# Will this change to a Trainium2 kernel pass its check?

The kernel runs 3 model parts in a row (pythia1b, helium, granmoe) on the 8 cores of one Trainium2 chip. It is written with Tile and Bass and kept as a source tree under src/, which a build step joins into one file. The check builds it, runs it in the instruction-level simulator with the race detector on, and compares the outputs with a reference. The source before the change passes.

## The change

~~~diff
--- a/src/common/rows.py
+++ b/src/common/rows.py
@@ -1,21 +1,21 @@
 from src.common import evacuate, transpose
 from src.common.names import P
 Q = 96
-def turn_one(k, s, own, tensors, *marks):
+def turn_one(k, s, own, tensors, *marks, engine=None):
     bank = k.banks.next(s)
     done = transpose.into(k, bank, [(bank.b[0:Q, P * t:P * (t + 1)], own[:, Q * t:Q * (t + 1)]) for t in range(2)], P, *marks)
     for t, rows in enumerate(tensors):
-        s.frees(evacuate.copy(k, k.nc.vector, bank, done, rows[:, 0], bank.b[0:Q, P * t:P * (t + 1)]), rows)
+        s.frees(evacuate.copy(k, engine or k.nc.vector, bank, done, rows[:, 0], bank.b[0:Q, P * t:P * (t + 1)]), rows)
     s.frees(done, own)
 def send_one(k, tensors):
     k.x.send_home([rows[:] for rows in tensors], lambda r: [(rows[:, r], rows[:, 0]) for rows in tensors])
-def turn(k, s, own, which, rows, out, *marks):
+def turn(k, s, own, which, rows, out, *marks, engine=None):
     nc, n = k.nc, len(which)
     bank = k.banks.next(s)
     pairs = [(bank.b[0:Q, P * (n * t + i):P * (n * t + i + 1)], own[j][:, Q * t:Q * (t + 1)]) for t in range(2) for i, j in enumerate(which)]
     done = transpose.into(k, bank, pairs, P, *marks)
     src = bank.b[0:Q, 0:2 * P * n].rearrange("p (t f) -> p t f", t=2)
-    there = evacuate.copy(k, nc.vector, bank, done, out, src)
+    there = evacuate.copy(k, engine or nc.vector, bank, done, out, src)
     s.frees(done, *(own[j] for j in which))
     s.frees(there, rows)
 def send(k, dst, src):
--- a/src/helium/fold.py
+++ b/src/helium/fold.py
@@ -1,5 +1,6 @@
 from src.common import evacuate, fold
 from src.common.names import ALU
+from src.common.order import wait
 from src.helium.config import ROWS
 def last_rows(k, s):
     p, nc, acc = k.he, k.nc, k.he.acc24
@@ -16,6 +17,15 @@
     s.frees(done, p.recv[j])
     s.frees(there, p.own[j], row)
     return there
+def tile_on_dve(k, s, j):
+    p, nc, acc, row = k.he, k.nc, k.py.acc[0], k.py.own[1][j]
+    wait(nc.vector, k.mark.get("acc"))
+    first, m = fold.parts_on_dve(k, acc, p.recv[j])
+    m = k.dve.up(nc.vector.tensor_tensor(out=acc[:, 0, :], in0=acc[:, 0, :], in1=acc[:, 1, :], op=ALU.add), after=m)
+    k.mark["acc"] = there = k.dve.up(nc.vector.tensor_tensor(out=p.own[j][:], in0=acc[:, 0, :], in1=row[:], op=ALU.add), after=m)
+    s.frees(first, p.recv[j])
+    s.frees(there, p.own[j], row, acc)
+    return there
 def arrived(k, s):
     p = k.he
     s.frees(k.pool.up(k.nc.gpsimd.tensor_copy(out=p.seen[:], in_=p.recv[1][0:1, 0, 0:16])), p.seen, p.recv[1])
--- a/src/schedule.py
+++ b/src/schedule.py
@@ -21,7 +21,7 @@
     with tc.manual_schedule():
         setup.early(k)
         first_loads(k)
-        k.x = Exchange(k, [t[:] for t in targets] + [t[:, :, :, :] for t in (k.py.late_rows, k.he.all_rows)], 17)
+        k.x = Exchange(k, [t[:] for t in targets] + [t[:, :, :, :] for t in (k.py.late_rows, k.he.all_rows)], 18)
         first_rows(k)
         attention_and_late_rows(k)
         late_exchange(k)
@@ -79,7 +79,9 @@
         down.grid(k, s, LATE, EVEN)
     k.x.scatter_parts(p.recv[LATE][0][:], p.part[LATE][0][:])
     with Section(k) as s:
-        down.tiles(k, s, LATE, ODD)
+        wait(k.nc.sync, down.tiles(k, s, LATE, ODD[:1]))
+        k.stream.run(s, granmoe_load.cache(k, "v"), 2)
+        down.tiles(k, s, LATE, ODD[1:])
     k.x.scatter_parts(p.recv[LATE][1][:], p.part[LATE][1][:])
 def late_exchange(k):
     p = k.py
@@ -146,38 +148,41 @@
     scalar = k.nc.scalar
     with Section(k) as s:
         scalar.preload_act_table(ACT.Sqrt)
-        turned = keys.pairs(k, s, range(6))
-        early = fold.tile_on_dve(k, s, EARLY, 0)
+        turned = keys.pairs(k, s, range(4))
         helium_fold.last_rows(k, s)
-        turned += keys.pairs(k, s, range(6, 12))
-        rows.turn_one(k, s, p.own[EARLY][0], p.first_rows, early)
+        turned += keys.pairs(k, s, range(4, 12))
     k.x.send(k.gr.y1[:], he.own24[:], repeat="R p t -> S p R t")
     with Section(k) as s:
         helium_down.tiles(k, s, range(9, 16, 2))
     k.x.scatter_parts(he.recv[1][:], he.part[1][:])
-    rows.send_one(k, p.first_rows)
-    with Section(k) as s:
-        down.tiles(k, s, EARLY, ODD[4:5], scalar)
+    with Section(k) as s:
         h, squared = granmoe_norm.rows(k, s)
-        wait(k.nc.sync, h)
-        k.stream.run(s, granmoe_load.cache(k, "v"))
         root = granmoe_norm.root(k, s, squared)
         there = granmoe_project.emit(k, s, h, root)
-        down.tiles(k, s, EARLY, ODD[5:6], scalar)
+        down.tiles(k, s, EARLY, ODD[4:5], scalar)
         new, marks = granmoe_project.turn(k, s, there)
-        down.tiles(k, s, EARLY, ODD[6:], scalar)
+        early = fold.tile_on_dve(k, s, EARLY, 0)
+        folded = helium_fold.tile_on_dve(k, s, 0)
+        down.tiles(k, s, EARLY, ODD[5:], scalar)
+        rows.turn_one(k, s, p.own[EARLY][0], p.first_rows, early, engine=scalar)
         helium_fold.arrived(k, s)
+    rows.send_one(k, p.first_rows)
     k.x.scatter_parts(p.recv[EARLY][1][:], p.part[EARLY][1][:])
+    with Section(k) as s:
+        there = granmoe_scores.emit(k, s, turned, *marks)
+        rows.turn(k, s, he.own, (0,), he.rows, he.rows[:, :, 0, 0:128], folded, engine=scalar)
+    rows.send(k, he.all_rows[:, :, :, 0:128], he.rows[:, :, :, 0:128])
+    with Section(k) as s:
+        folded = helium_fold.tile(k, s, 1)
+        there = granmoe_mix.turn(k, s, there)
+        wait(k.nc.sync, there)
+        rows.turn(k, s, he.own, (1,), he.rows, he.rows[:, :, 0, 128:256], folded, engine=scalar)
+    rows.send(k, he.all_rows[:, :, :, 128:256], he.rows[:, :, :, 128:256])
     rows.store(k, [ENG.SP], [*rows.both(k.nc.sync, p.rows[LATE], p.late_rows, out[0][192:384, :]),
                             *rows.half(k.nc.sync, [t[:] for t in p.first_rows], out[0][0:192, :], 0)])
     with Section(k) as s:
-        there = granmoe_scores.emit(k, s, turned, *marks)
-        folded = [helium_fold.tile(k, s, j) for j in range(2)]
-        there = granmoe_mix.turn(k, s, there)
-        rows.turn(k, s, he.own, (0, 1), he.rows, he.rows[:, :, 0], *folded)
         there = granmoe_mix.values(k, s, [there, new])
         output.project(k, s, there)
-    rows.send(k, he.all_rows, he.rows)
     output.send(k)
     with Section(k) as s:
         folded = fold.tile(k, s, EARLY, 1)
@@ -186,7 +191,7 @@
 def ends(k):
     p = k.py
     with Section(k) as s:
-        warm.fill(k, s, 50)
+        warm.fill(k, s, 16)
         output.finish(k, s)
     k.nc.scalar.dma_start(out=k.outs[2][:, :], in_=k.gr.rows[:])
     seen(k)
~~~

## Review

The diff moves loads, folds, sends and stores in src/schedule.py and adds tile_on_dve to src/helium/fold.py. What does src/schedule.py look like before the change, in its order of sections and sends?

~~~text
$ cat -n src/schedule.py | sed -n '1,80p'
1	from src.common import rows, setup, warm
2	from src.common.exchange import Exchange
3	from src.common.kernel import Kernel
4	from src.common.names import ACT, ENG
5	from src.common.order import Section, wait
6	from src.granmoe import keys, load as granmoe_load, mix as granmoe_mix, norm as granmoe_norm, output, project as granmoe_project
7	from src.granmoe import rotation, scores as granmoe_scores
8	from src.granmoe.plan import Plan as GranmoePlan
9	from src.helium import down as helium_down, fold as helium_fold, gate, load as helium_load, norm as helium_norm
10	from src.helium.config import LAST
11	from src.helium.plan import Plan as HeliumPlan
12	from src.pythia1b import down, fold, load, mix, norm, project, scores, tables, up
13	from src.pythia1b.config import EARLY, LATE
14	from src.pythia1b.plan import Plan as PythiaPlan
15	EVEN, ODD = range(0, 16, 2), range(1, 16, 2)
16	def run(tc, ins, outs):
17	    k = Kernel(tc, ins, outs)
18	    setup.place(k)
19	    k.py, k.he, k.gr = PythiaPlan(k), HeliumPlan(k), GranmoePlan(k)
20	    targets = [*k.py.recv[LATE], *k.py.recv[EARLY], *k.py.y, k.gr.y1, *k.he.recv, k.he.recv24, k.gr.recv, *k.py.first_rows, k.py.rows[EARLY]]
21	    with tc.manual_schedule():
22	        setup.early(k)
23	        first_loads(k)
24	        k.x = Exchange(k, [t[:] for t in targets] + [t[:, :, :, :] for t in (k.py.late_rows, k.he.all_rows)], 17)
25	        first_rows(k)
26	        attention_and_late_rows(k)
27	        late_exchange(k)
28	        helium(k)
29	        granmoe(k)
30	        ends(k)
31	        k.x.close()
32	    k.arena.close()
33	def first_loads(k):
34	    with Section(k) as s:
35	        load.rows(k, s)
36	        k.nc.scalar.preload_act_table(ACT.Sqrt)
37	        k.stream.batch(s, k.small[5], load.angles(k) + granmoe_load.angles(k), k.nc.scalar)
38	        k.stream.batch(s, k.small[0], k.vectors[0].loads(), k.nc.sync)
39	        k.stream.batch(s, k.small[1], k.vectors[1].loads(), k.nc.sync)
40	        wait(k.nc.gpsimd, k.mark["x", 2])
41	        s.frees(k.pool.up(k.nc.gpsimd.memset(k.py.seen[:], 0.0)), k.py.seen)
42	def first_rows(k):
43	    load.own_columns(k)
44	    with Section(k) as s:
45	        for name, marks in zip(("w_k", "w_q", "w_v"), (k.stream.run(s, w) for w in load.projections(k))):
46	            for i, mark in enumerate(marks):
47	                k.mark[name, i] = mark
48	        k.stream.run(s, load.weights(k))
49	        vectors, more = norm.emit(k, s)
50	        project.emit(k, s, vectors, more)
51	def attention_and_late_rows(k):
52	    p = k.py
53	    with Section(k) as s:
54	        k.stream.run(s, helium_load.gate_up(k, 0, range(4)))
55	        k.stream.run(s, helium_load.gate_up(k, 0, range(4, 8), 1), 2)
56	        rest = scores.emit(k, s)
57	        k.nc.scalar.preload_act_table(ACT.Gelu_apprx_tanh)
58	        late = up.Late(k, s)
59	        late.steps(2)
60	        project.turn_values(k, s)
61	        for one in rest:
62	            scores.divide(k, s, *one)
63	        late.steps(2)
64	        mix.turn(k, s, LATE)
65	        late.steps(2)
66	        mix.values(k, s, LATE)
67	        late.steps(1)
68	        mix.turn(k, s, EARLY)
69	        late.steps(1)
70	        mix.values(k, s, EARLY)
71	        late.finish()
72	        s.frees(k.mark["scores"], p.q, p.k)
73	    with Section(k) as s:
74	        tables.residual(k, s)
75	        rotation.spread(k, s)
76	    rotation.emit(k)
77	    granmoe_mix.halves(k)
78	    with Section(k) as s:
79	        down.grid(k, s, LATE, EVEN)
80	    k.x.scatter_parts(p.recv[LATE][0][:], p.part[LATE][0][:])
~~~

The diff imports wait from src.common.order and moves marks between sections. What do the waits and the Section look like in src/common/order.py?

~~~text
$ cat -n src/common/order.py | sed -n '1,80p'
1	class Count:
2	    def __init__(self, tc, name):
3	        self.name, self.sem = name, tc.alloc_semaphore(name)
4	        self.n = 0
5	        self.entry = 0
6	        self.seen = {}
7	    def up(self, inst, after=None, by=1):
8	        if after is not None and after[1] > after[0].entry:
9	            inst.wait_op(after[0].sem, after[1] - after[0].entry, "sem-ge")
10	        inst.then_inc(self.sem, by)
11	        self.n += by
12	        return self, self.n
13	def flat(marks):
14	    for mark in marks:
15	        if isinstance(mark, list):
16	            yield from flat(mark)
17	        elif mark is not None:
18	            yield mark
19	def wait(engine, *marks):
20	    for mark in flat(marks):
21	        count, value = mark
22	        if value > count.entry and value > count.seen.get(engine, 0):
23	            engine.wait_ge(count.sem, value - count.entry)
24	            count.seen[engine] = value
25	class Section:
26	    def __init__(self, k):
27	        self.k, self.done, self.last, self.constants = k, {}, {}, {}
28	    def __enter__(self):
29	        for count in self.k.counts:
30	            count.entry = count.n
31	            count.seen = {}
32	        self.guard = self.k.tc.tile_critical(done=self.done)
33	        self.guard.__enter__()
34	        self.banks = {}
35	        self.k.section = self
36	        return self
37	    def frees(self, mark, *tensors):
38	        count, value = mark
39	        assert value > count.entry, "a mark from before this section"
40	        for t in tensors:
41	            before = self.last.get((t.name, count.name))
42	            self.last[t.name, count.name] = (count, max(value, before[1] if before else 0), t)
43	    def __exit__(self, *exc):
44	        if exc[0] is None:
45	            for bank in self.banks.values():
46	                for mark in flat([bank.free]):
47	                    if mark[1] > mark[0].entry:
48	                        self.frees(mark, bank.tensor)
49	            for count, value, t in self.last.values():
50	                self.done.setdefault((count.sem, value - count.entry), []).append(t[:])
51	            for count in self.k.counts:
52	                if count.n > count.entry:
53	                    self.done.setdefault((count.sem, count.n - count.entry), [])
54	            if self.done:
55	                self.done[next(iter(self.done))].extend(t[:] for t in self.constants.values())
56	            self.k.section = None
57	        return self.guard.__exit__(*exc)
~~~

src/common/order.py showed that a mark at or below count.entry produces no wait, that a Section resets seen, and that frees asserts a mark of the current section. The new tile_on_dve uses fold.parts_on_dve and the mark acc. What does pythia's fold in src/pythia1b/fold.py do with its accumulator, own tiles and the mark acc?

~~~text
$ cat -n src/pythia1b/fold.py | sed -n '1,60p'
1	from src.common import evacuate, fold
2	from src.common.names import ALU
3	from src.common.order import wait
4	from src.pythia1b.config import HALF, columns
5	def tile_on_dve(k, s, half, j):
6	    nc, p = k.nc, k.py
7	    recv, out, acc = p.recv[half][j], p.own[half][j], p.acc[half]
8	    wait(k.nc.vector, k.mark.get("acc"))
9	    done, m = fold.parts_on_dve(k, acc, recv)
10	    m = k.dve.up(nc.vector.tensor_tensor(out=acc[:, 0, :], in0=acc[:, 0, :], in1=acc[:, 1, :], op=ALU.add), after=m)
11	    there = k.dve.up(nc.vector.scalar_tensor_tensor(out=out[:], in0=acc[:, 0, :], scalar=p.bias[:, j:j + 1], in1=p.xct[:, j, columns(half)], op0=ALU.add, op1=ALU.add), after=m)
12	    k.mark["acc"] = there
13	    s.frees(done, recv)
14	    s.frees(there, out, acc, p.bias, p.xct)
15	    return there
16	def tile(k, s, half, j):
17	    p = k.py
18	    bank = k.banks.next(s)
19	    recv, out = p.recv[half][j], p.own[half][j]
20	    done = fold.parts(k, bank, bank.f[:, 0:HALF], [recv[:, r, :] for r in range(8)])
21	    there = evacuate.add_tensor(k, bank, done, out[:], bank.f[:, 0:HALF], p.xct[:, j, columns(half)], p.bias[:, j:j + 1])
22	    s.frees(done, recv)
23	    s.frees(there, out, p.bias, p.xct)
24	    return there
~~~

Which memory offsets and tensors does src/pythia1b/plan.py place, in particular acc?

~~~text
$ cat -n src/pythia1b/plan.py | sed -n '1,80p'
1	from src.common.names import BF, F32, P
2	from src.pythia1b.config import FF_TILES, HALF, K, Q, ROWS
3	class Plan:
4	    def __init__(self, k):
5	        a = k.arena.place
6	        self.w_k = a("early", 0, "w_k", [P, K, 256], BF, (0, 2))
7	        self.w_q = a("early", 8192, "w_q", [P, K, 256], BF, (0, 2))
8	        self.w_v = a("early", 16384, "w_v", [P, K, 256], BF, (0, 2))
9	        self.x = [a("early", 24576 + 4096 * i, f"x{i}", [P, 2048], BF, (0, 1)) for i in range(3)]
10	        self.xt = a("early", 36864, "xt", [P, K, ROWS], BF, (1, 2))
11	        self.ha = a("early", 49152, "ha", [P, K, ROWS + 2], BF, (1, 2))
12	        self.hm = a("hm", 0, "hm", [P, K, ROWS + 2], BF, (1, 6))
13	        self.w_o = a("mlp", 0, "w_o", [P, 2, 2048], BF, (0, 10))
14	        self.w_up = [a("mlp", 8192 * (1 + i), f"w_up{i}", [P, 4, 1024], BF, (0, 6)) for i in range(4)]
15	        self.w_down = [a("mlp", 8192 * (5 + i), f"w_down{i}", [P, 2, 2048], BF, (0, 10)) for i in range(4)]
16	        self.stats = a("att", 14208, "stats", [P, 2, 4, 6], F32, (1, 2))
17	        self.sums = a("att", 14400, "sums", [P, 2], F32, (1, 2))
18	        self.junk = a("att", 5376, "junk", [P, 2048], BF, (1, 1))
19	        self.mv = a("att", 14496, "mv", [P, 2, 3], F32, (1, 2))
20	        self.var = a("att", 14528, "var", [P, 2, 2], F32, (1, 2))
21	        self.split = a("att", 14560, "split", [P, 2, 2, 3], BF, (1, 2))
22	        self.mean = a("part", 6144, "mean_bc", [P, ROWS], F32, (2, 8))
23	        self.root = a("part", 7680, "root_bc", [P, ROWS], F32, (2, 8))
24	        self.tmp = [a("part", 9216 + 1536 * i, f"tmp{i}", [P, ROWS], F32, (2, 2)) for i in range(2)]
25	        self.pre = [a("part", 9216 + 768 * i, f"pre{i}", [P, HALF], F32, (3, 8)) for i in range(4)]
26	        self.folded = a("const", 1632, "folded", [P, 14, 2], F32, (2, 6))
27	        self.up_bias = a("const", 1760, "up_bias", [P, FF_TILES, 2], F32, (2, 6))
28	        self.soft = a("const", 1536, "soft", [Q, 4, 4], F32, (3, 4))
29	        self.bias = a("const", 1600, "bias_od", [P, 2], F32, (0, 11))
30	        self.xc = a("att", 2304, "xc", [P, 3, 256], BF, (1, 6))
31	        self.angle_rows = a("att", 1536, "angle_rows", [Q, 2, P], BF, (0, 1))
32	        self.angles = a("part", 2048, "angles", [Q, 4, 4, 32], BF, (0, 2))
33	        self.xct = a("att", 0, "xct", [P, 2, ROWS], BF, (0, 11))
34	        self.cos = a("att", 3840, "cos", [64, ROWS], BF, (0, 2))
35	        self.sin = a("att", 4608, "sin", [64, ROWS], BF, (0, 2))
36	        self.k = a("att", 5376, "k", [P, 2, ROWS], BF, (2, 4))
37	        self.q = a("att", 6912, "q", [P, 2, ROWS], BF, (2, 4))
38	        self.v = a("att", 8448, "v", [P, 3, 256], BF, (2, 4))
39	        self.vt = a("part", 0, "vt", [P, 2, ROWS], BF, (2, 4))
40	        self.turn = a("att", 9984, "turn", [64, 2, ROWS], F32, (2, 2))
41	        self.p = [a("att", 9984 + 768 * i, f"p{i}", [Q, ROWS], BF, (3, 4)) for i in range(4)]
42	        self.pt = [a("att", 3840, "pt_early", [P, 2, HALF], BF, (4, 4)), a("att", 13056, "pt_late", [P, 3, HALF], BF, (4, 4))]
43	        self.mix = [a("att", 1536, "mix_early", [P, 2, HALF], BF, (4, 10)), a("att", 4608, "mix_late", [P, 2, HALF], BF, (4, 5))]
44	        self.hid = [[a("hid", 3072 * (1 - h) + 384 * f, f"hid{h}{f}", [P, HALF], BF, (4, 5) if h else (6, 10)) for f in range(FF_TILES)] for h in range(2)]
45	        self.part = [[a("part", at + 3072 * j, f"part{h}{j}", [P, 8, HALF], BF, life) for j in range(2)] for h, (at, life) in enumerate(((6144, (8.5, 11)), (0, (5, 6))))]
46	        self.recv = [None, [a("late", 3072 * j, f"recv1{j}", [P, 8, HALF], BF, (0, 6)) for j in range(2)]]
47	        self.recv[0] = [a(*at, f"recv0{j}", [P, 8, HALF], BF, life) for j, (at, life) in enumerate(((("att", 2304), (7, 11)), (("mlp", 24576), (10, 11))))]
48	        self.y = [a("late", 6144 + 3072 * j, f"y{j}", [P, 8, HALF], BF, (0, 10)) for j in range(2)]
49	        self.own = [[a("small", 6144 + 768 * (1 - h) + 384 * j, f"own{h}{j}", [P, HALF], BF, (5, 11)) for j in range(2)] for h in range(2)]
50	        self.seen = a("const", 1824, "seen", [1, 16], BF, (0, 1))
51	        self.acc = [a("early", 29824, "acc0", [P, 4, HALF], F32, (10, 10)), a("early", 56320, "acc1", [P, 4, HALF], F32, (6, 6))]
52	        self.first_rows = [a(*at, f"first_rows{t}", [Q, 8, P], BF, (10, 11)) for t, at in enumerate((("mlp", 38912), ("small", 384)))]
53	        self.rows = [a("mlp", 20480, "rows01", [Q, 2, 8, P], BF, (10, 11)), a("small", 8448, "rows1", [Q, 2, 1, 256], BF, (6, 11))]
54	        self.late_rows = k.nc.dram_tensor("late_rows", [Q, 2, 8, 256], BF)
~~~

How does src/common/arena.py place tensors by region, and does it know which tiles share bytes?

~~~text
$ cat -n src/common/arena.py | sed -n '1,60p'
1	from concourse import mybir
2	from src.common.names import BF, F32
3	REGIONS = {
4	    "const": 2752,
5	    "late": 12288,
6	    "small": 12064,
7	    "mlp": 73728,
8	    "early": 61504,
9	    "hm": 12352,
10	    "att": 14592,
11	    "hid": 6144,
12	    "part": 12288,
13	    "tail": 5120,
14	}
15	class Arena:
16	    def __init__(self, nc):
17	        self.nc = nc
18	        self.base, at = (nc.sbuf_base + 31) // 32 * 32, 0
19	        self.guard = nc.sbuf_tensor("arena", [128, sum(REGIONS.values())], mybir.dt.uint8)
20	        self.guard.__enter__()
21	        self.start = {}
22	        for name, size in REGIONS.items():
23	            self.start[name] = at
24	            at += size
25	        self.placed = []
26	    def close(self):
27	        self.guard.__exit__(None, None, None)
28	    def place(self, region, at, name, shape, dtype, phases):
29	        size = {BF: 2, F32: 4}[dtype]
30	        for n in shape[1:]:
31	            size *= n
32	        assert at % 32 == 0 and at + size <= REGIONS[region], (name, at, size, REGIONS[region])
33	        lo = self.start[region] + at
34	        for other, a, b, life in self.placed:
35	            if lo < b and a < lo + size:
36	                assert phases[0] > life[1] or life[0] > phases[1], f"{name} {phases} meets {other} {life}"
37	        self.placed.append((name, lo, lo + size, phases))
38	        return self.nc.alloc_sbuf_tensor_at(name, shape, dtype, offset=self.base + lo)
~~~

Hazard list: the early load of the v cache on bytes still live, acc0 shared with other tiles, lost order of folded before rows.turn. src/pythia1b/plan.py placed acc0 at early 29824; the arena asserts that overlapping tiles have disjoint phases, with no link to program order. What does src/granmoe/plan.py place, above all v?

~~~text
$ cat -n src/granmoe/plan.py | sed -n '1,70p'
1	from src.common.names import BF, F32, P
2	from src.granmoe.config import K, KEYS, PAIRS, ROWS, RUN
3	class Plan:
4	    def __init__(self, k):
5	        a = k.arena.place
6	        self.w_q = a("tail", 0, "g_w_q", [P, K, P], BF, (0, 10))
7	        self.w_kv = a("tail", 2048, "g_w_kv", [P, K, P], BF, (0, 10))
8	        self.rot = a("tail", 4096, "g_rot", [P, 3, P], BF, (0, 10))
9	        self.sel = a("small", 9472, "g_sel", [P, 2, P], BF, (0, 6))
10	        self.swp = a("small", 9984, "g_swp", [P, 2, P], BF, (0, 6))
11	        self.angles = a("tail", 4864, "g_angles", [P, 64], BF, (5, 6))
12	        self.angle_row = a("tail", 4992, "g_angle_row", [1, 64], BF, (0, 6))
13	        self.w_o = a("mlp", 36864, "g_w_o", [P, 1024], BF, (8, 10))
14	        self.keys = a("hm", 0, "g_keys", [P, 64 * PAIRS * RUN], BF, (8, 9))
15	        self.v = a("att", 5376, "g_v", [P, 64 * (PAIRS * RUN + 1)], BF, (5, 10))
16	        self.halves = a("const", 1856, "g_halves", [P, 2 * ROWS], BF, (0, 11))
17	        self.kt = a("early", 0, "g_kt", [P, PAIRS, KEYS], BF, (9, 10))
18	        self.y1 = a("small", 0, "g_y1", [P, K, ROWS], BF, (0, 11))
19	        self.sq = a("early", 14720, "g_sq", [P, K, ROWS], BF, (10, 10))
20	        self.h = a("early", 15104, "g_h", [P, K, ROWS], BF, (10, 10))
21	        self.root = a("early", 15488, "g_root", [P, ROWS], F32, (10, 10))
22	        self.qkv = a("early", 15584, "g_qkv", [P, 2, ROWS], BF, (10, 10))
23	        self.qb = a("early", 15680, "g_qb", [P, PAIRS * 52], BF, (10, 10))
24	        self.vn = a("early", 21152, "g_vn", [ROWS, P], BF, (10, 10))
25	        self.p = a("early", 21440, "g_p", [48, KEYS], BF, (10, 10))
26	        self.fresh = a("early", 17728, "g_fresh", [ROWS, 48], BF, (10, 10))
27	        self.pt = a("early", 20672, "g_pt", [P, RUN, 48], BF, (10, 10))
28	        self.mix = a("early", 18016, "g_mix", [P, 2, ROWS], BF, (10, 10))
29	        self.y2 = a("early", 18112, "g_y2", [P, K, ROWS], BF, (11, 11))
30	        self.rows = a("early", 18496, "g_rows", [ROWS, 1024], BF, (11, 11))
31	        self.soft = a("early", 20544, "g_soft", [48, 4], F32, (10, 10))
32	        self.diagonal = a("early", 20576, "g_diagonal", [48, 48], BF, (10, 10))
33	        self.recv = a("small", 3072, "g_recv", [P, 8, 192], BF, (0, 11))
~~~

src/granmoe/plan.py gave v phases 5 to 10 at att 5376, and kt, qb and the like early offsets below 29824. The diff splits scores, mix.turn and mix.values over three sections. Which marks and tiles does src/granmoe/mix.py use and free?

~~~text
$ cat -n src/granmoe/mix.py | sed -n '1,60p'
1	from src.common.names import ALU, P
2	from src.common.order import wait
3	from src.granmoe.config import OLD, PAIRS, ROWS, RUN
4	N = 2 * ROWS
5	def halves(k):
6	    t = k.gr.halves
7	    k.nc.gpsimd.memset(t[:], 0.0)
8	    for d in range(2):
9	        k.nc.gpsimd.memset(t[64 * d:64 * d + 64].rearrange("p (i d g) -> p i d g", d=2, g=2)[:, :, d], 1.0)
10	def turn(k, s, there):
11	    nc, p = k.nc, k.gr
12	    bank = k.banks.next(s)
13	    wait(nc.tensor, bank.free, there)
14	    for r in range(RUN):
15	        for d in range(2):
16	            nc.tensor.matmul(bank.f[64 * d:64 * d + 64, N * r:N * (r + 1)], lhsT=p.p[:, 64 * r:64 * r + 64], rhs=p.diagonal[:], start=True, stop=True)
17	    at = N * RUN
18	    done = k.pe.up(nc.tensor.matmul(bank.f[0:ROWS, at:at + N], lhsT=p.p[:, OLD:].to_broadcast([N, ROWS]), rhs=p.diagonal[:], start=True, stop=True))
19	    wait(nc.vector, done)
20	    mask = p.halves[:].unsqueeze(1).to_broadcast([P, RUN, N])
21	    k.dve.up(nc.vector.tensor_tensor(out=p.pt[:], in0=bank.f[:, 0:at].rearrange("p (r n) -> p r n", n=N), in1=mask, op=ALU.mult))
22	    own = k.use(k.ident)[0:ROWS, 0:ROWS].unsqueeze(2).to_broadcast([ROWS, ROWS, 2])
23	    pair = lambda t: t.rearrange("b (c g) -> b c g", g=2)
24	    bank.free = there = k.dve.up(nc.vector.tensor_tensor(out=pair(p.fresh[:]), in0=pair(bank.f[0:ROWS, at:at + N]), in1=own, op=ALU.mult))
25	    s.frees(done, p.p, p.diagonal)
26	    s.frees(there, p.pt, p.fresh, p.halves)
27	    return there
28	def values(k, s, there):
29	    nc, p = k.nc, k.gr
30	    bank = k.banks.next(s)
31	    wait(nc.tensor, bank.free, there)
32	    for i in range(PAIRS):
33	        for o in range(0, RUN, 2):
34	            n, at = min(2, RUN - o), 64 * (RUN * i + o)
35	            nc.tensor.matmul(bank.f[:, 8 * i:8 * i + 4 * n], lhsT=p.v[:, at:at + P], rhs=p.pt[:, o:o + n, 4 * i:4 * i + 4], start=i + o == 0, stop=False, skip_group_check=True)
36	    out = bank.f[:, 0:8 * PAIRS].rearrange("e (i o n) -> e i o n", o=2, n=4)[:, :, 0]
37	    done = k.pe.up(nc.tensor.matmul(out, lhsT=p.vn[:], rhs=p.fresh[:].rearrange("b (i n) -> b i n", n=4), start=False, stop=True, skip_group_check=True))
38	    marks = []
39	    for o, (engine, copy, count) in enumerate(((nc.vector, nc.vector.tensor_copy, k.dve), (nc.scalar, nc.scalar.copy, k.act))):
40	        wait(engine, done)
41	        for g in range(2):
42	            src = bank.f[64 * o:64 * o + 64, 0:8 * PAIRS].rearrange("e (i o d g) -> e i o d g", o=2, d=2, g=2)[:, :, o, :, g]
43	            there = count.up(copy(out=p.mix[64 * g:64 * g + 64, o].rearrange("e (i d) -> e i d", d=2), in_=src))
44	        marks.append(there)
45	        s.frees(there, p.mix)
46	    bank.free = marks
47	    s.frees(done, p.pt, p.v, p.fresh, p.vn)
48	    return marks
~~~

Marks cross sections for scores as well. What does src/granmoe/scores.py return from emit, and does a tile stay unfreed when its section ends?

~~~text
$ cat -n src/granmoe/scores.py | sed -n '1,70p'
1	from src.common import softmax
2	from src.common.order import wait
3	from src.granmoe.config import KEYS, PAIRS
4	def emit(k, s, marks, *more):
5	    nc, p = k.nc, k.gr
6	    bank = k.banks.next(s)
7	    out = bank.f[0:48, 0:KEYS]
8	    wait(nc.tensor, bank.free, *more)
9	    for i in range(PAIRS):
10	        wait(nc.tensor, marks[i])
11	        inst = nc.tensor.matmul(out, lhsT=p.qb[:, 48 * i:48 * i + 48], rhs=p.kt[:, i, :], start=i == 0, stop=i == PAIRS - 1)
12	    done = k.pe.up(inst)
13	    there = softmax.powers(k, bank, done, out, p.p[:], p.soft)
14	    there = softmax.diagonal(k, there, p.diagonal[:], k.use(k.ident)[0:48, 0:48], p.soft)
15	    k.mark["g_scores"] = done
16	    s.frees(done, p.qb, p.kt)
17	    s.frees(there, p.p, p.soft, p.diagonal)
18	    return there
~~~

The diff's k.stream.run loads v earlier, with depth 2. How do the lanes, the depth argument and the waits in src/common/stream.py work then?

~~~text
$ cat -n src/common/stream.py | sed -n '1,45p'
1	from src.common.order import Count, wait
2	LANES = 8
3	class Stream:
4	    def __init__(self, k):
5	        self.nc = k.nc
6	        self.lanes = [Count(k.tc, f"lane{i}") for i in range(LANES)]
7	        self.marks = []
8	    def load(self, s, tensor, dst, src, depth=LANES):
9	        queue = self.nc.sync
10	        wait(queue, *(self.marks[-n] for n in {depth, LANES} if n <= len(self.marks)))
11	        mark = self.lanes[len(self.marks) % LANES].up(queue.dma_start(out=dst, in_=src), by=16)
12	        self.marks.append(mark)
13	        s.frees(mark, tensor)
14	        return mark
15	    def batch(self, s, count, loads, queue):
16	        for _, dst, src in loads:
17	            mark = count.up(queue.dma_start(out=dst, in_=src), by=16)
18	        s.frees(mark, *(tensor for tensor, _, _ in loads))
19	        return mark
20	    def run(self, s, loads, depth=LANES):
21	        return [self.load(s, tensor, dst, src, depth) for tensor, dst, src in loads]
~~~

The new code passes the return value of down.tiles to wait. What does tiles in src/pythia1b/down.py return?

~~~text
$ cat -n src/pythia1b/down.py | sed -n '1,60p'
1	from src.common import evacuate, matmul
2	from src.common.names import P
3	from src.pythia1b.config import FF_TILES, HALF, HEAD_TILES
4	LAST = 2
5	def operands(k, half, d):
6	    p = k.py
7	    cols = slice(d * P, (d + 1) * P)
8	    pairs = [(p.w_o[:, m, cols], p.mix[half][:, m, :]) for m in range(HEAD_TILES)]
9	    return pairs + [(p.w_down[f // 2][:, f % 2, cols], p.hid[half][f][:]) for f in range(FF_TILES)]
10	def tile(k, s, half, d, engine):
11	    nc, p = k.nc, k.py
12	    bank = k.banks.next(s)
13	    done = matmul.group(k, bank, bank.f[:, 0:HALF], operands(k, half, d))
14	    there = evacuate.copy(k, engine or (nc.scalar if d // 2 % 2 else nc.vector), bank, done, p.part[half][d % 2][:, d // 2, :], bank.f[:, 0:HALF])
15	    s.frees(there, p.part[half][d % 2])
16	    return done
17	def used(k, s, half, done):
18	    p = k.py
19	    s.frees(done, p.w_o, *p.w_down, p.mix[half], *p.hid[half])
20	def tiles(k, s, half, which, engine=None):
21	    for d in which:
22	        done = tile(k, s, half, d, engine)
23	    used(k, s, half, done)
24	    return done
25	def grid(k, s, half, which):
26	    nc, p = k.nc, k.py
27	    made = matmul.Grid(k, s, len(which), HALF)
28	    pairs = [operands(k, half, d) for d in which]
29	    n = len(pairs[0])
30	    for c in range(n - LAST):
31	        for i, both in enumerate(pairs):
32	            made.add(i, *both[c])
33	    for i, both in enumerate(pairs):
34	        for c in range(n - LAST, n):
35	            inst = made.add(i, *both[c], c == n - 1)
36	        if i % 2:
37	            done, r = k.pe.up(inst), which[i - 1] // 2
38	            out, src = p.part[half][which[i] % 2][:, r:r + 2, :], made.bank(i).f[:, 0:2 * HALF].rearrange("p (i t) -> p i t", i=2)
39	            s.frees(evacuate.copy(k, nc.scalar if i // 2 % 2 else nc.vector, made.bank(i), done, out, src), p.part[half][which[i] % 2])
40	    used(k, s, half, done)
41	    made.close()
42	    return done
~~~

The new sync wait on mix.turn's mark ends its section without any later sync instruction. Does docs/ say how an engine whose wait is its last instruction in a critical section is joined before the semaphores start again?

~~~text
$ grep -rnE 'tile_critical|critical section|done=' docs
(library or docs, not printed)
~~~

The docs grep pointed to docs/trainium-docs/programming-models/02-tile.md lines 118 to 160 for critical sections. Do those lines demand that an engine that merely waits, such as sync after mix.turn, be joined?

~~~text
$ cat -n docs/trainium-docs/programming-models/02-tile.md | sed -n '116,172p'
(library or docs, not printed)
~~~

The page 02-tile.md said in lines 118 to 172 that, for sections with done=, Tile keeps one running count of each listed semaphore up to the end of the context, offsets the body's own wait_ge by what was reached when the section began, orders accesses to tensors that alloc_sbuf_tensor_at put, with different names, on shared bytes, in code beyond a body and where a body begins or ends, and holds back the core's own increment of a listed semaphore till the section before has its full count. That leaves the final sync wait without a hazard there. Among the files still unread are softmax.py and warm.py. Does the changed kernel pass the check?

## Verdict

1. The change loads v in the LATE section, folds helium tile 0 on DVE, evacuates row turns on ACT, splits the all_rows send in two and moves sends and stores.
2. v lies at att 5376 with phases (5, 10); k, q and v of pythia end in phase 4. arena.place asserts disjoint phases, Tile orders accesses at section edges to tensors that alloc_sbuf_tensor_at placed on shared bytes under different names, and sync also waits for down.tiles, which returns done.
3. Lanes: stream.load hands marks[-2] and marks[-8] to order.wait, which skips those from before the section; the lanes' semaphores are listed in done, and Tile holds back the core's own increment of a listed semaphore till the section before has its full count.
4. acc0 at early 29824 (10, 10) is shared by two DVE folds; the wait on k.mark["acc"] separates them.
5. folded of helium tile 0 and the there of scores.emit and of mix.turn now cross sections, so order.wait skips them in the later section; own, p, pt, fresh and diagonal are in done through frees, and Tile orders them.
6. The heaviest risk is the lost mark order in 5, which frees closes. Open but likely harmless: the sliced remote send and warm.fill(16), whose code was not read.

Forecast: passes.

## The check

~~~text
tile_stack_pythia1b_helium_granmoe.py: 49 modules, 1665 lines
Relative error of output 0 in the simulator: 3.685e-03
Relative error of output 1 in the simulator: 4.500e-03
Relative error of output 2 in the simulator: 4.597e-03
1 passed
~~~

## What the pass rests on

The changed kernel passed, with relative errors of at most 4.597e-03. The wait on k.mark["acc"] in the new tile_on_dve is a candidate, and its two sides run on one engine. What do the docs say about two instructions on one engine that overlap in memory without a wait?

~~~text
$ grep -rnE '[Ss]ame engine|one engine|same-engine|RaceCondition|race detector' docs
(library or docs, not printed)
~~~

For the wait on k.mark["acc"], does lib/concourse say whether the simulator's race detector counts accesses of one engine as ordered?

~~~text
$ grep -rnE 'RaceCondition|[Ss]ame.engine.*(order|race|pipelin)|race.*same engine|WAR.*engine' lib/concourse
(library or docs, not printed)
~~~

The docs lines did not settle a write after a read on one engine, so the wait on acc stays undecided. The mark early joins two engines: the lines of src/pythia1b/fold.py put the fold on DVE, and transpose.into makes PE wait for the marks given. Does the check fail once turn_one gets no such mark in the same section?

The mark early guards own[EARLY][0]. In the changed section fold.tile_on_dve writes that tile on the vector engine, and rows.turn_one transposes it on the tensor engine later in the same critical section, where Tile adds no waits between the instructions of the body. transpose.into waits for the marks it is given and for bank.free. The bank copies of down.tiles between them run on scalar and follow PE, so they likely order nothing behind the fold. Without early the transpose should read own[EARLY][0] unordered against the write, a data race.

~~~diff
--- a/src/schedule.py
+++ b/src/schedule.py
@@ -164,7 +164,7 @@
         early = fold.tile_on_dve(k, s, EARLY, 0)
         folded = helium_fold.tile_on_dve(k, s, 0)
         down.tiles(k, s, EARLY, ODD[5:], scalar)
-        rows.turn_one(k, s, p.own[EARLY][0], p.first_rows, early, engine=scalar)
+        rows.turn_one(k, s, p.own[EARLY][0], p.first_rows, engine=scalar)
         helium_fold.arrived(k, s)
     rows.send_one(k, p.first_rows)
     k.x.scatter_parts(p.recv[EARLY][1][:], p.part[EARLY][1][:])
~~~

The build likely succeeds and the simulator's race detector stops the run with RaceCondition on own00, between the fold's write on the vector engine and the transpose's read on the tensor engine.

~~~text
tile_stack_pythia1b_helium_granmoe.py: 49 modules, 1665 lines
E   concourse.bass_interp.WorkerRaceCondition: Worker process crashed during simulation: 1 (exit code 1), 2 (exit code 1), 3 (exit code 1), 4 (exit code 1), 5 (exit code 1), 6 (exit code 1), 7 (exit code 1), 8 (exit code 1)
E   Worker 1 raised bass_rust.RaceCondition: Single-core race (core 0)
E   READ(timed_kernel/own00_184) without proper synchronization with prior op WRITE(timed_kernel/own00_184) which is DVE instruction #232, but this READ is only synchronized with DVE instructions through #226.
E   Prior Instruction I-2777 : DVE TensorScalarPtr wait:S[dve]>=227 out=[dt.bfloat16@timed_kernel/own00_184_set:[[192, 128], [1, 192]]] in=[dt.float32@timed_kernel/acc0_189_set:[[768, 128], [1, 192]], dt.float32@timed_kernel/bias_od_138_set:[[2, 128], [1, 1]], dt.bfloat16@timed_kernel/xct_142_set:[[768, 128], [1, 192]]] op0=AluOpType.add reverse0=False op1=AluOpType.add reverse1=False apply_transpose=False is_tensor_scalar_addr=False is_scalar_tensor_tensor=True is_tensor_tensor_scan=False negate_second_output=False  update:S[dve]++1 layer=timed_kernel
E   Current Instruction I-2820 :  PE Matmult wait:S[act]>=94 out=[dt.bfloat16@bank4_set:[[1024, 96], [1, 128]]] in=[dt.bfloat16@timed_kernel/ident_94_set:[[128, 128], [1, 128]], dt.bfloat16@timed_kernel/own00_184_set:[[192, 128], [1, 96]]] start_tensor_calc=True stop_tensor_calc=True is_transpose=True tile_size=(128, 128) tile_position=(0, 0)  layer=timed_kernel
E   Prior WRITE AP: PhysicalAccessPattern(ap=[[192, 128], [1, 192]], offset=0, dtype=dt.bfloat16, dynamic_ap_info=None, memref='timed_kernel/own00_184', memsetref='timed_kernel/own00_184_set', shape_register=None, bass_ap=None)
E   Current READ AP: PhysicalAccessPattern(ap=[[192, 128], [1, 96]], offset=0, dtype=dt.bfloat16, dynamic_ap_info=None, memref='timed_kernel/own00_184', memsetref='timed_kernel/own00_184_set', shape_register=None, bass_ap=None)
E   Shadow view of prior WRITE:1779
E   Shadow view of current READ:1780
E   Prior Instruction Traceback:
E     File "test_sim_stack_pythia1b_helium_granmoe.py", line 1161, in test_tile_stack_pythia1b_helium_granmoe
E       _rtest()
E     File "test_sim_stack_pythia1b_helium_granmoe.py", line 867, in test_tile_stack_pythia1b_helium_granmoe
E       _ret = tile_stack_pythia1b_helium_granmoe_kernel(tc, ins, outs)
E     File "src/main.py:15, in tile_stack_pythia1b_helium_granmoe_kernel
E       schedule__run(tc, ins, outs)
E     File "src/schedule.py:29, in schedule__run
E       schedule__granmoe(k)
E     File "src/schedule.py:164, in schedule__granmoe
E       early = pythia1b_fold__tile_on_dve(k, s, pythia1b_config__EARLY, 0)
E     File "src/pythia1b/fold.py:11, in pythia1b_fold__tile_on_dve
E       there = k.dve.up(nc.vector.scalar_tensor_tensor(out=out[:], in0=acc[:, 0, :], scalar=p.bias[:, j:j + 1], in1=p.xct[:, j, pythia1b_config__columns(half)], op0=common_names__ALU.add, op1=common_names__ALU.add), after=m)
E   Current Instruction Traceback:
E     File "test_sim_stack_pythia1b_helium_granmoe.py", line 1161, in test_tile_stack_pythia1b_helium_granmoe
E       _rtest()
E     File "test_sim_stack_pythia1b_helium_granmoe.py", line 867, in test_tile_stack_pythia1b_helium_granmoe
E       _ret = tile_stack_pythia1b_helium_granmoe_kernel(tc, ins, outs)
E     File "src/main.py:15, in tile_stack_pythia1b_helium_granmoe_kernel
E       schedule__run(tc, ins, outs)
E     File "src/schedule.py:29, in schedule__run
E       schedule__granmoe(k)
E     File "src/schedule.py:167, in schedule__granmoe
E       common_rows__turn_one(k, s, p.own[pythia1b_config__EARLY][0], p.first_rows, engine=scalar)
E     File "src/common/rows.py:6, in common_rows__turn_one
E       done = common_transpose__into(k, bank, [(bank.b[0:common_rows__Q, common_names__P * t:common_names__P * (t + 1)], own[:, common_rows__Q * t:common_rows__Q * (t + 1)]) for t in range(2)], common_names__P, *marks)
E     File "src/common/transpose.py:6, in common_transpose__into
E       inst = nc.tensor.transpose(out, in_, k.use(k.ident)[0:rows, 0:rows])
E   caused by RuntimeError: in instruction I-2820: OpDebugInfo(OpDebugInfoData { op_name: None, tensorizer_id: None, filename: Some("tile_stack_pythia1b_helium_granmoe.py"), lineno: Some(219), bass_funcname: Some("common_transpose__into"), kernel_name: Some("test_tile_stack_pythia1b_helium_granmoe:timed_kernel"), 
E   (The other workers' errors are in this exception's `raised`, and on stderr.)
1 failed
~~~

## Why

In the changed src/schedule.py, fold.tile_on_dve writes p.own[EARLY][0] on DVE and rows.turn_one transposes it on PE in the same section. Per 02-tile.md, Tile puts no waits of its own between instructions of one tile_critical body; the mark early, passed on to transpose.into, makes PE wait. With early alone removed, the run stopped with RaceCondition: PE's read of own00 was synchronized with DVE only through #226, while the write was #232. The runs do not isolate the other orders, such as the acc wait between the two folds, the earlier load of v, the split all_rows send, or he.own[0], whose mark folded crosses sections. For own00, DVE writer and PE reader shared a section, with early passed between them, before the change and in the version that passed; the run without that mark raced.

Read before the verdict: src/schedule.py:1-80, src/common/order.py:1-80, src/pythia1b/fold.py:1-60, src/pythia1b/plan.py:1-80, src/common/arena.py:1-60, src/granmoe/plan.py:1-70, src/granmoe/mix.py:1-60, src/granmoe/scores.py:1-70, src/common/stream.py:1-45, src/pythia1b/down.py:1-60, docs/trainium-docs/programming-models/02-tile.md:116-172.
